# Will this change to a Trainium2 kernel pass its check?

The kernel runs 3 model parts in a row (gptneo, difft, gpt2xl) on the 8 cores of one Trainium2 chip. It is written with Tile and Bass and kept as a source tree under src/, which a build step joins into one file. The check builds it, runs it in the instruction-level simulator with the race detector on, and compares the outputs with a reference. The source before the change passes.

## The change

~~~diff
--- a/src/common/rows.py
+++ b/src/common/rows.py
@@ -14,7 +14,7 @@
 def complete(eng, k, n):
     for j in (n - 1, n):
         eng.wait_ge(k.s.gfree[j % G], j // G + 1)
-def turn(k, n, yT, width, ready, out, after=()):
+def turn(k, n, yT, width, ready, out, after=(), act=False):
     pe, s = k.pe, k.s
     p, chunks, tok = yT.shape
     pe.wait_ge(*ready)
@@ -26,11 +26,11 @@
         for j in range(here):
             last = pe.transpose(bank[:tok, j * p : j * p + p], yT[:, c0 + j, :], k.m.identb[:p, :p])
         last.then_inc(s.gfull[b], 1)
-        eng = k.dve if n % 2 else k.act
+        by_act = act or n % 2 == 0
+        eng, copy = (k.act, k.act.copy) if by_act else (k.dve, k.dve.tensor_copy)
         for pair in after:
             eng.wait_ge(*pair)
         eng.wait_ge(s.gfull[b], n // G + 1)
-        copy = eng.tensor_copy if n % 2 else eng.copy
         if width == RUNS:
             n_el = min(here * p, width - c0 * p)
             last = copy(out=out[:tok, c0 * p : c0 * p + n_el], in_=bank[:tok, :n_el])
@@ -43,9 +43,9 @@
     return n
 def collected(k, j):
     return ((k.m.yrow, []), (k.m.yrow, [(k.s.txy, exchange.ENGINES)]), (k.m.yrow3, []), (k.m.yrow2, []))[j]
-def prepare(k, at, n, j, yT, e):
+def prepare(k, at, n, j, yT, e, act=False):
     out, after = collected(k, j)
-    n = turn(k, n, yT, k.rows[j].shape[2], (k.s.ex_v, 10 * (e + 1)), out[:], after)
+    n = turn(k, n, yT, k.rows[j].shape[2], (k.s.ex_v, 10 * (e + 1)), out[:], after, act)
     at["y", j] = n - 1
     return n
 def publish(k, at, n, j, yT):
--- a/src/common/softmax.py
+++ b/src/common/softmax.py
@@ -1,11 +1,13 @@
 from src.common.ctx import ACT, ALU, AX
-def exps(k, pe, v, x, out, scale, mx, nm, rs, free):
-    dve, act, w = k.dve, k.act, out[0].shape[1]
-    for h in range(len(out)):
+def maxima(k, pe, v, heads, w, scale, mx, nm):
+    dve = k.dve
+    for h in range(heads):
         dve.wait_ge(pe[0], pe[1] + 1 + h)
         dve.reduce_max(out=mx[:, h : h + 1], in_=k.bank[4 + h][:, :w], axis=AX.X).then_inc(v[0], 1)
-    dve.wait_ge(v[0], v[1] + len(out))
+    dve.wait_ge(v[0], v[1] + heads)
     dve.tensor_scalar(out=nm, in0=mx, scalar1=-scale, scalar2=None, op0=ALU.mult).then_inc(v[0], 1)
+def exps(k, v, x, out, scale, nm, rs, free):
+    act, w = k.act, out[0].shape[1]
     act.wait_ge(v[0], v[1] + len(out) + 1)
     for pair in free:
         act.wait_ge(*pair)
--- a/src/difft/attn.py
+++ b/src/difft/attn.py
@@ -9,16 +9,18 @@
 def scores(k, at, n, i):
     m, s, pe = k.m, k.s, k.pe
     w = (i + 1) * 128
-    p, st, q, q0 = double(k, "d_p", i), stats(k, i), single(k, "d_q", i), i * 128 if i else 0
+    st, q, q0 = stats(k, i), single(k, "d_q", i), i * 128 if i else 0
     pe.wait_ge(s.rt_v, 4 * (GROUP_OF[i] + 1))
     pe.wait_ge(s.ds_x, 2 * i)
     for hh in range(H):
         out = k.bank[4 + hh]
         pe.matmul(out[:, :w], q[:, hh, q0 : q0 + 128], m.d_k[:, hh, :w], start=True, stop=False)
         pe.matmul(out[:, w - 128 : w], m.identb[:], m.maskd[:], start=False, stop=True).then_inc(s.ds_pe, 1)
+    softmax.maxima(k, (s.ds_pe, 2 * i), (s.ds_v, 3 * i), H, w, SCALE, st("mx"), st("nm"))
+def exps(k, at, n, i):
+    s, st, p = k.s, stats(k, i), double(k, "d_p", i)
     free = [(s.dw_pe, i - 1)] if i >= 2 else []
-    out = [p[:, hh, :w] for hh in range(H)]
-    softmax.exps(k, (s.ds_pe, 2 * i), (s.ds_v, 3 * i), s.ds_x, out, SCALE, st("mx"), st("nm"), st("rs"), free)
+    softmax.exps(k, (s.ds_v, 3 * i), s.ds_x, [p[:, hh, : (i + 1) * 128] for hh in range(H)], SCALE, st("nm"), st("rs"), free)
 def weights(k, at, n, i):
     m, s, dve = k.m, k.s, k.dve
     dg, st = double(k, "d_dg", i), stats(k, i)
--- a/src/gpt2xl/enter.py
+++ b/src/gpt2xl/enter.py
@@ -5,7 +5,7 @@
 from src.order import E
 def send(k, at, n):
     m, s = k.m, k.s
-    n = rows.turn(k, n, m.y1T[:, :, :16], 1536, (s.ex_v, own.DVE * (E["e0"] + 1)), m.xo)
+    n = rows.turn(k, n, m.y1T[:, :, :16], 1536, (s.ex_v, own.DVE * (E["e0"] + 1)), m.xo, act=True)
     rows.complete(k.pool, k, n - 1)
     k.pool.remote_dma_broadcast_einops(m.x3[:, :1536], m.xo[:], s.ag_x, s.txx, repeat="R p f -> S (R p) f")
     return n
--- a/src/gpt2xl/exchange.py
+++ b/src/gpt2xl/exchange.py
@@ -5,6 +5,7 @@
 def attn_fold(k, at, n):
     m, s = k.m, k.s
     e, q, x = E["x0"], Q["x0"], m.x_own[:]
+    k.dve.wait_ge(s.ex_v, own.DVE * e)
     k.dve.memset(own.shaped(m.ex_ta, P, C, A)[HALF:, C - 1, :], 0.0)
     ps = own.fold(k, e, (s.a2a_x0, exchange.SENDERS), [m.x_recv[:]], m.sel6, D, C, A)
     own.add(k, e, x, ps, x)
--- a/src/gpt2xl/plan.py
+++ b/src/gpt2xl/plan.py
@@ -70,7 +70,7 @@
 def first_keys(k, gate):
     return cache(k, "k", "x_k0", (0, PAIRS // 2), gate)
 def other_keys(k, gate):
-    return cache(k, "k", "x_k1", (PAIRS // 2, PAIRS), [*gate, (k.s.ag_x, 16)])
+    return cache(k, "k", "x_k1", (PAIRS // 2, PAIRS), gate)
 def value_load(k, gate):
     return cache(k, "v", "x_v", (0, PAIRS), gate)
 def up_load(k):
--- a/src/gptneo/attn.py
+++ b/src/gptneo/attn.py
@@ -18,8 +18,8 @@
         if nk == 3:
             pe.matmul(out[:, :128], m.identb[:], m.maskf[:], start=False, stop=False)
         pe.matmul(out[:, w - 128 : w], m.identb[:], m.maskd[:], start=False, stop=True).then_inc(s.at_pe, 1)
-    out = [m.p[:, hh, :w] for hh in range(H)]
-    softmax.exps(k, (s.at_pe, 3 * t), (s.at_v, 7 * t), s.at_x, out, SCALE, m.mx[:], m.nm[:], m.rs[:], [])
+    softmax.maxima(k, (s.at_pe, 3 * t), (s.at_v, 7 * t), H, w, SCALE, m.mx[:], m.nm[:])
+    softmax.exps(k, (s.at_v, 7 * t), s.at_x, [m.p[:, hh, :w] for hh in range(H)], SCALE, m.nm[:], m.rs[:], [])
 def weights(k, at, n, t):
     m, s, pe, dve = k.m, k.s, k.pe, k.dve
     nk = span(t)[1]
--- a/src/schedule.py
+++ b/src/schedule.py
@@ -90,7 +90,7 @@
     )
     n = go(
         k, at, n, (own.fetch,), (dprep.cut,), (dprep.tables,), (dqkv.heads, 0, Q), (dqkv.heads, 0, KK), (dqkv.turn, 0, Q), (dqkv.values, 0),
-        (dqkv.turn, 0, KK), down(1, 0), (dattn.scores, 0), down(1, 1), (dattn.weights, 0), (dattn.turn, 0), down(1, 2), (dattn.mix, 0),
+        (dqkv.turn, 0, KK), down(1, 0), (dattn.scores, 0), (dattn.exps, 0), down(1, 1), (dattn.weights, 0), (dattn.turn, 0), down(1, 2), (dattn.mix, 0),
         down(1, 3), (dattn.out, 0), down(1, 4), (doproj.tile, 0), down(1, 5), down(1, 6), down(1, 7), (dex.attn_fold, 0), down(2, 0),
         (dex.attn_norm, 0, False), *(down(2, u) for u in range(1, 4)), (dex.enter_fold, 1),
     )
@@ -104,27 +104,27 @@
     keys = lambda *us: [(xkeys.turn, u) for u in us]
     n = go(
         k, at, n, *up(0, 0), *up(0, 1), *up(0, 2), *up(0, 3), (own.fetch,), (dqkv.heads, 1, Q), (dqkv.heads, 1, KK), (neo_out.last,),
-        (dqkv.turn, 1, Q), (dqkv.heads, 2, Q), (dqkv.turn, 1, KK), (rows.prepare, 0, k.m.y0T[:], E["d3"]), (dqkv.heads, 2, KK),
-        (dqkv.values, 1), (rows.publish, 0, k.m.y0T[:]), (dqkv.turn, 2, Q), (dqkv.values, 2), (load, xplan.first_keys, ("dv", 2)),
-        (dqkv.turn, 2, KK),
+        (dqkv.turn, 1, Q), (dqkv.heads, 2, Q), (dqkv.turn, 1, KK), (dqkv.heads, 2, KK), (dqkv.values, 1), (dqkv.turn, 2, Q), (dqkv.values, 2),
+        (load, xplan.first_keys, ("dv", 2)), (dqkv.turn, 2, KK),
     )
     n = go(
-        k, at, n, (dattn.scores, 1), down(0, 0), down(0, 1), (dattn.weights, 1), down(0, 2), (dattn.turn, 1), (dattn.scores, 2), (dattn.mix, 1),
-        (dattn.weights, 2), (dattn.out, 1), (dattn.turn, 2), (doproj.tile, 1), (dattn.mix, 2), (dex.fold_out, 0), (dattn.scores, 3),
-        (dattn.out, 2), (xenter.send,), (doproj.tile, 2), (dattn.weights, 3), *keys(0, 1), (dattn.turn, 3), *keys(2), (dattn.mix, 3),
-        (dex.attn_fold, 1), (dattn.out, 3), (dex.attn_norm, 1, False), (doproj.tile, 3), (load, xplan.other_keys, ("do", 3)),
+        k, at, n, (dattn.scores, 1), (dattn.exps, 1), down(0, 0), down(0, 1), (dattn.weights, 1), down(0, 2), (dattn.turn, 1), (dattn.scores, 2),
+        (dattn.mix, 1), (dattn.exps, 2), (rows.prepare, 0, k.m.y0T[:], E["d3"], True), (dattn.out, 1), (dattn.weights, 2), (doproj.tile, 1),
+        (rows.publish, 0, k.m.y0T[:]), (dattn.turn, 2), (dattn.scores, 3), (dattn.mix, 2), (dattn.exps, 3), (dex.fold_out, 0), (xenter.send,),
+        (dattn.out, 2), (dattn.weights, 3), (doproj.tile, 2), (dattn.turn, 3), *keys(0), (dattn.mix, 3), *keys(1, 2), (dattn.out, 3),
+        (xenter.norm, False), (doproj.tile, 3), (load, xplan.other_keys, ("do", 3)),
     )
     n = go(
-        k, at, n, (xenter.norm, False), *keys(3, 4, 5), (xenter.pick,), (dex.attn_fold, 2), (xqkv.project,), (dex.attn_norm, 2, False),
-        (rows.arrived, 0), (xenter.own_rows,), (load, xplan.value_load, ("xq",)), *keys(*range(6, 12)), (xattn.scores,), part(1, 0),
-        (xattn.rows,), (load, xplan.up_load), (xattn.softmax,), part(1, 1), gate(1, 0), part(1, 2), gate(1, 1), (xattn.spread,), part(1, 3),
-        gate(1, 2), gate(1, 3), (xattn.mix,), (load_by_act, xplan.down_loads),
+        k, at, n, *keys(3, 4, 5), (dex.attn_fold, 1), (xenter.pick,), (dex.attn_norm, 1, False), (xqkv.project,), (rows.arrived, 0),
+        (xenter.own_rows,), (load, xplan.value_load, ("xq",)), *keys(*range(6, 12)), (xattn.scores,), part(1, 0), (xattn.rows,),
+        (load, xplan.up_load), (xattn.softmax,), part(1, 1), gate(1, 0), gate(1, 1), part(1, 2), (xattn.spread,), part(1, 3), (xattn.mix,),
+        (load_by_act, xplan.down_loads), gate(1, 2), gate(1, 3),
     )
     return go(
-        k, at, n, down(1, 0), (xblocks.oproj,), (own.fetch,), *(down(1, u) for u in range(1, 6)), part(2, 0), part(2, 1), (xex.attn_fold,),
-        part(2, 2), (xex.attn_centre,), part(2, 3), (xex.attn_norm,), *(gate(2, c) for c in range(4)),
-        (dex.fold_out, 1), (rows.prepare, 1, k.m.y1T[:, :, :48], E["e1"]), (rows.publish, 1, k.m.y1T[:, :, :48]), (rows.arrived, 1), (xblocks.up,),
-        *(down(2, u) for u in range(3)),
+        k, at, n, (xblocks.oproj,), (own.fetch,), (dex.attn_fold, 2), down(1, 0), (dex.attn_norm, 2, False), *(down(1, u) for u in range(1, 6)),
+        (xex.attn_fold,), part(2, 0), (xex.attn_centre,), part(2, 1), (xex.attn_norm,), gate(2, 0), gate(2, 1), *up(2, 2), *up(2, 3),
+        (dex.fold_out, 1), (rows.prepare, 1, k.m.y1T[:, :, :48], E["e1"]), (rows.publish, 1, k.m.y1T[:, :, :48]), (rows.arrived, 1),
+        (xblocks.up,), *(down(2, u) for u in range(3)),
     )
 def gpt2xl(k, at, n):
     last, y2 = k.m.y1T[:, :, 48:], k.m.y2T[:]
~~~

## Review

The change moves steps in src/schedule.py, splits softmax.exps and drops the ag_x gate of other_keys. How does go in src/schedule.py call each step?

~~~text
$ cat -n src/schedule.py | sed -n '1,80p'
1	from src import layout, sections
2	from src.common import consts, own, rows, stream
3	from src.common.ctx import G
4	from src.difft import attn as dattn
5	from src.difft import exchange as dex
6	from src.difft import ffn as dffn
7	from src.difft import oproj as doproj
8	from src.difft import plan as dplan
9	from src.difft import prep as dprep
10	from src.difft import qkv as dqkv
11	from src.gpt2xl import attn as xattn
12	from src.gpt2xl import blocks as xblocks
13	from src.gpt2xl import enter as xenter
14	from src.gpt2xl import exchange as xex
15	from src.gpt2xl import keys as xkeys
16	from src.gpt2xl import plan as xplan
17	from src.gpt2xl import qkv as xqkv
18	from src.gptneo import attn, exchange, ffn, norm_in, oproj, own_in, plan, qkv
19	from src.gptneo import config as neo
20	from src.gptneo import out as neo_out
21	from src.loads import J
22	from src.order import E
23	Q, KK = 0, 1
24	def run(k):
25	    layout.take(k)
26	    with sections.section(k):
27	        at = {}
28	        n = front(k, at)
29	        n = feed(k, at, n)
30	        n = difft(k, at, n)
31	        gpt2xl(k, at, n)
32	        sections.finish(k)
33	    sections.store(k)
34	def go(k, at, n, *steps):
35	    for step, *args in steps:
36	        after = step(k, at, n, *args)
37	        n = n if after is None else after
38	    return n
39	def load(k, at, n, make, *slots):
40	    stream.issue(k, J, make(k, *([(k.s.gfull[at[j] % G], at[j] // G + 1)] for j in slots)))
41	def load_by_act(k, at, n, make):
42	    stream.issue(k, J, make(k), k.act)
43	def front(k, at):
44	    by_act, first, rest = plan.loads(k, consts.loads(k))
45	    stream.issue(k, J, by_act, k.act)
46	    stream.issue(k, J, first)
47	    k.pid = k.sp.partition_id()
48	    ours, small = dplan.small(k)
49	    stream.issue(k, J, rest(ours, small + xplan.small(k)))
50	    k.act.preload_act_table_set(own.TABLE)
51	    consts.fill(k)
52	    n = go(k, at, 0, (norm_in.stats, 0))
53	    consts.build(k)
54	    n = go(k, at, n, (norm_in.scale, 0), (consts.first,), (norm_in.turn, 0, 0), (norm_in.stats, 1), (norm_in.turn, 0, 1))
55	    for t in range(neo.T):
56	        steps = [
57	            (norm_in.stats, t + 1), (qkv.queries, t), (attn.scores, t - 1), (norm_in.scale, t + 1), (qkv.keys, t), (norm_in.turn, t + 1, 0),
58	            (attn.weights, t - 1), (qkv.values, t), (attn.mix, t - 1), (norm_in.turn, t + 1, 1), (oproj.tile, t - 1),
59	        ]
60	        steps = [s for s in steps if 0 <= s[1] < neo.T]
61	        if t == 0:
62	            steps = steps[1:]
63	        if t == 1:
64	            steps.insert(2, (consts.settle, 0))
65	        if t == 2:
66	            steps += [(consts.vectors, 0)]
67	        if t == 3:
68	            steps = [
69	                (norm_in.stats, 4), (qkv.queries, 3), (consts.settle, 1), (attn.scores, 2), (own_in.load, 0), (norm_in.scale, 4), (qkv.keys, 3),
70	                (own_in.load, 1), (norm_in.turn, 4, 0), (attn.weights, 2), (exchange.attn_fold, 0), (qkv.values, 3), (attn.mix, 2),
71	                (exchange.attn_centre, 0), (norm_in.turn, 4, 1), (oproj.tile, 2), *((consts.vectors, i) for i in range(1, 6)), (consts.settle, 2),
72	            ]
73	        if t == 4:
74	            steps = [
75	                (exchange.attn_norm, 0, False), (attn.scores, 3), (qkv.queries, 4), (qkv.keys, 4), (attn.weights, 3), (attn.scores, 4),
76	                (attn.mix, 3), (qkv.values, 4), (oproj.tile, 3), (attn.weights, 4),
77	            ]
78	        n = go(k, at, n, *steps)
79	    return n
80	def feed(k, at, n):
~~~

src/schedule.py lines 34-38 show that go calls each step in list order and threads the bank counter n through. The order of stages must match indices E and Q. What are E and Q in src/order.py?

~~~text
$ grep -rnE . src/order.py
1:ROWS = ("o0", "o1", "o2", "d0", "p0", "d1", "d2", "d3", "e0", "p1", "p2", "x0", "e1", "e2", "x1")
2:E = {name: i for i, name in enumerate(ROWS)}
3:Q = {name: i for i, name in enumerate(r for r in ROWS if r[0] != "e" and r not in ("d3", "x1"))}
~~~

The xenter steps moved in order. What do send, norm, pick and own_rows in src/gpt2xl/enter.py wait for and touch?

~~~text
$ cat -n src/gpt2xl/enter.py | sed -n '1,54p'
1	from src.common import exchange, own, rownorm, rows
2	from src.common.chunks import chunk
3	from src.common.ctx import ALU, G
4	from src.gpt2xl.config import A, B, B_A, B_O, C, D, G_A, P
5	from src.order import E
6	def send(k, at, n):
7	    m, s = k.m, k.s
8	    n = rows.turn(k, n, m.y1T[:, :, :16], 1536, (s.ex_v, own.DVE * (E["e0"] + 1)), m.xo)
9	    rows.complete(k.pool, k, n - 1)
10	    k.pool.remote_dma_broadcast_einops(m.x3[:, :1536], m.xo[:], s.ag_x, s.txx, repeat="R p f -> S (R p) f")
11	    return n
12	def norm(k, at, n, load):
13	    m, s, dve = k.m, k.s, k.dve
14	    for pad in (m.x3[:, D:], m.x3n[:, D:], m.x_recv[:, D:], m.qd[:]):
15	        last = dve.memset(pad, 0.0)
16	    last.then_inc(s.q_v, 1)
17	    dve.wait_ge(s.ag_x, exchange.SENDERS)
18	    dve.tensor_copy(out=m.x3[:, 1536:D], in_=m.x3[:, :64]).then_inc(s.in_v, 1)
19	    dve.wait_ge(s.in_v, 1)
20	    if load:
21	        own.fetch(k, at, n)
22	    rownorm.stats(k, m.x3[:, :D], m.x_bn, m.x_mv[:], m.x_ln[:], m.x_rs[:], (s.in_v, 1), (s.in_a, 0))
23	    dve.wait_ge(s.in_a, 2)
24	    dve.tensor_scalar(
25	        out=m.x3n[:, :D], in0=m.x3[:, :D], scalar1=m.x_mv[:, 0:1], scalar2=m.x_rs[:, 0:1], op0=ALU.subtract, op1=ALU.mult
26	    ).then_inc(s.in_v, 1)
27	def pick(k, at, n):
28	    m, s, pe, dve = k.m, k.s, k.pe, k.dve
29	    cols = lambda first, c: m.vc3[:, first : first + c].unsqueeze(2).to_broadcast([P, c, B])
30	    pe.wait_ge(s.in_v, 4)
31	    for half, c0 in enumerate((0, 8)):
32	        b, here = n % G, min(8, C - c0)
33	        pe.wait_ge(s.gfree[b], n // G)
34	        for j in range(here):
35	            last = pe.matmul(k.bank[b][:, j * B : j * B + B], chunk(m.x3n[:], D, c0 + j), m.selx, start=True, stop=True)
36	        last.then_inc(s.gfull[b], 1)
37	        dve.wait_ge(s.gfull[b], n // G + 1)
38	        dve.wait_ge(s.in_v, 4 + half)
39	        ps = k.bank[b][:, : here * B].rearrange("p (c t) -> p c t", c=here)
40	        dve.tensor_tensor(out=m.x_ta[:, :here], in0=ps, in1=cols(G_A + c0, here), op=ALU.mult).then_inc(s.gfree[b], 1)
41	        dve.wait_ge(s.gfree[b], n // G + 1)
42	        dve.tensor_tensor(out=m.x_h[:, c0 : c0 + here, :], in0=m.x_ta[:, :here], in1=cols(B_A + c0, here), op=ALU.add).then_inc(s.in_v, 1)
43	        n += 1
44	    return n
45	def own_rows(k, at, n):
46	    m, s, pe, dve, b = k.m, k.s, k.pe, k.dve, n % G
47	    pe.wait_ge(s.gfree[b], n // G)
48	    for c in range(C):
49	        last = pe.matmul(k.bank[b][:, c * A : c * A + A], chunk(m.x3[:], D, c), m.selown[:], start=True, stop=True)
50	    last.then_inc(s.gfull[b], 1)
51	    dve.wait_ge(s.gfull[b], n // G + 1)
52	    bias = m.vc3[:, B_O : B_O + C].unsqueeze(2).to_broadcast([P, C, A])
53	    dve.tensor_tensor(out=m.x_own[:], in0=k.bank[b][:, : C * A].rearrange("p (c t) -> p c t", c=C), in1=bias, op=ALU.add).then_inc(s.gfree[b], 1)
54	    return n + 1
~~~

src/gpt2xl/enter.py showed that send fills m.xo and broadcasts into m.x3 with ag_x, and src/order.py that the new order keeps p1, p2 and x0 in index order. The hazards are shared bytes and the dropped ag_x gate. Where does src/layout.py place the tiles?

~~~text
$ cat -n src/layout.py | sed -n '1,55p'
1	from src.common import arena, consts, sems
2	from src.common.ctx import BF16, F32
3	from src.difft import config as dif
4	from src.difft import plan as dplan
5	from src.gpt2xl import config as xl
6	from src.gpt2xl import plan as xplan
7	from src.gptneo import config as neo
8	from src.gptneo import plan as nplan
9	def take(k):
10	    sems.take(k)
11	    place(k)
12	    arena.banks(k)
13	    consts.views(k)
14	def place(k):
15	    k.base = (k.nc.sbuf_usable_end - k.nc.sbuf_bytes_remaining + 31) // 32 * 32
16	    part = arena.row(
17	        k, 0,
18	        ("cb", [128, consts.COLS], BF16), ("ident", [128, 128], F32), ("hsel", [128, 2], F32), ("half", [128, 2], F32), ("ones", [128, 128], F32),
19	        ("eps", [128, 1], F32), ("vc1", [128, neo.VECS], F32), ("vc2", [128, dif.VECS], F32), ("vc3", [xl.P, xl.VECS], F32),
20	        ("vc4", [128, xl.VECS4], F32), ("vc5", [xl.LAST, 1], F32), ("lamc", [dif.E, 4], F32), ("lamp", [dif.E, 2], F32), ("lame", [128, 2], F32),
21	        ("cutv", [128, 2], F32), ("x_core", [128, 8], F32), ("selown", [128, xl.A], BF16), ("x3", [128, xl.WIDE], BF16),
22	        ("ex_sq", [128, 512], F32), ("ex_ta", [128, 512], F32), ("ex_st", [128, 32], F32), ("ex_mm", [128, 32], F32),
23	        ("ex_ln", [128, 32], F32), ("ex_rs", [128, 32], F32), ("hown0", [128, 512], BF16), ("hown1", [128, 512], BF16),
24	        ("res", [128, neo.C, neo.T * neo.A], F32), ("y0T", [128, neo.C, neo.T * neo.A], BF16),
25	    )
26	    recv = arena.row(k, part, ("part0", [128, 2, 2048], BF16), ("part1", [128, 2, 2048], BF16))
27	    arena.row(k, part, ("cst", [128, consts.COLS], F32))
28	    arena.row(
29	        k, recv + 16384,
30	        ("vb1", [128, neo.B_UP], BF16), ("vrow1", [neo.M, 128], BF16), ("vb2", [128, dif.VECS], BF16), ("lamr", [4, dif.E], BF16),
31	        ("vrow3", [xl.VECS, xl.P], BF16), ("vrow4", [xl.VECS4, 128], BF16), ("vrow5", [1, xl.LAST], BF16),
32	    )
33	    gather = arena.row(k, recv, ("recv", [128, 5, 2048], BF16))
34	    arena.row(k, recv + 1024, ("d_recv", [128, 5, dif.D], BF16))
35	    arena.row(k, recv + 16384, ("x_recv", [xl.B, xl.WIDE], BF16))
36	    front = arena.row(
37	        k, gather, ("hT0", [128, 8, 16, 32], BF16), ("hT1", [128, 8, 16, 32], BF16), ("hT2", [128, 8, 16, 16], BF16), ("hid0", [128, 8, 2, 128], BF16)
38	    )
39	    arena.row(k, gather + 12288, ("xrow", [80, 2048], BF16))
40	    arena.row(k, gather + 4096, ("d_h0", [128, 8, 12, 16], BF16))
41	    dplan.third(k, gather)
42	    xplan.weights(k, gather + 4096, gather)
43	    arena.row(k, gather + 8192, ("yrow2", [xl.A, 2048], BF16))
44	    arena.row(k, gather + 16384, ("yrow3", [16, dif.D], BF16))
45	    arena.row(k, gather + 8192, ("d_h1", [128, 8, 12, 32], BF16))
46	    arena.row(k, gather + 16384, ("d_h2", [128, 8, 12, 16], BF16))
47	    arena.row(k, front - 4096, ("d_hid", [128, 4, 2, 128], BF16))
48	    up = nplan.front(k, front)
49	    qkv = dplan.attention(k, front)
50	    out = qkv + 24576
51	    down, end = nplan.ffn(k, up, up + 32768, out)
52	    dplan.extra(k, out + 6144)
53	    ends = [dplan.gates(k, up) - down, dplan.work(k, down) - end, xplan.matrices(k, front, qkv, out) - up, xplan.work(k, down + 12800) - end]
54	    print("layout", end, k.nc.sbuf_usable_end - k.base - end, ends)
55	    assert max(ends) <= 0
~~~

Loads by xplan decide the dropped ag_x gate. What gates and tiles do first_keys, other_keys, value_load and up_load use in src/gpt2xl/plan.py?

~~~text
$ cat -n src/gpt2xl/plan.py | sed -n '1,80p'
1	import numpy as np
2	from concourse import bass
3	from src.common import arena
4	from src.common.ctx import BF16, F32
5	from src.common.stream import Load
6	from src.gpt2xl.config import A, B, C, COLS, D, E, H, HALF, HID, HP, LAST, M, P, PAIRS, STEP, VECS4, WIDE
7	def core_table():
8	    t = np.zeros((8, 128, 8), np.float32)
9	    for r in range(8):
10	        for i in range(A):
11	            t[r, 2 * (A * r + i) + 1, i] = 1
12	        t[r, :, A] = r == 7
13	    return t.reshape(8 * 128, 8)
14	def matrices(k, keys, qkv, out):
15	    arena.row(k, keys, ("x_k", [128, PAIRS * 4, 128], BF16))
16	    arena.row(k, qkv, ("x_wq", [P, C, COLS], BF16), ("x_wk", [P, C, COLS], BF16), ("x_wv", [P, C, COLS], BF16))
17	    arena.row(k, qkv, ("x_v", [128, PAIRS * 4, 128], BF16))
18	    arena.row(k, keys, ("x_up", [P, C, HID], BF16))
19	    arena.row(k, qkv, ("x_dn", [128, M, D], BF16))
20	    return arena.row(k, out, ("x_wo", [128, HP, D], BF16), ("yrow", [80, 2048], BF16))
21	def work(k, at):
22	    at = arena.row(k, at, ("xo", [16, 1536], BF16))
23	    return arena.row(
24	        k, at,
25	        ("x_ta", [128, 8, B], F32), ("x3n", [128, WIDE], BF16), ("x_h", [P, C, B], BF16), ("x_bn", [128, 4, 6], F32), ("x_mv", [128, 2], F32),
26	        ("x_ln", [128, 1], F32), ("x_rs", [128, 1], F32), ("x_own", [P, C, A], F32), ("x_qkv", [128, 6, B], F32),
27	        ("qd", [128, B, H, 2], BF16), ("kd", [128, HP, B], F32), ("x_s", [128, PAIRS * 8], F32), ("x_x", [128, H, B], BF16),
28	        *((f"x_{v}", [PAIRS, 2 * H], F32) for v in ("mx", "m2", "nm", "r", "t", "es", "den", "ri", "psf")),
29	        ("x_tv", [128, HP, B], F32), ("x_mix", [128, HP, B], BF16), ("x_h2", [P, 8, C, A], BF16),
30	        ("x_pre", [128, M, B], F32), ("x_hid", [128, M, B], BF16), ("y2T", [P, C, A], BF16),
31	    )
32	def weights(k, first, second):
33	    arena.row(k, first, ("ptd", [128, PAIRS, 4, 2, 2, H], BF16))
34	    arena.row(k, second, ("x_p", [PAIRS, 8, 2 * H, 16], BF16), ("x_psx", [PAIRS, 2 * H, E], BF16))
35	def small(k):
36	    i, m, cleared = k.ins, k.m, [(k.s.cst_p, 2)]
37	    vec = lambda v: i["gpt2xl_" + v]
38	    own = lambda v: vec(v)[bass.ds(k.pid * STEP, COLS)].rearrange("(c p) -> c p", p=128)
39	    return [
40	        Load("x_core", m.x_core[:], k.nc.inline_tensor(core_table(), name="core_table")[bass.ds(k.pid * 128, 128), :]),
41	        *(ld for j, v in enumerate(("g_a", "b_a", "b_o", "g_m", "b_m", "b_down")) for ld in (
42	            Load("x_" + v, m.vrow3[j * C : j * C + C - 1, :], vec(v)[: D - HALF].rearrange("(c p) -> c p", p=P), cleared),
43	            Load("x_" + v + "_4", m.vrow3[j * C + C - 1 : j * C + C, :HALF], vec(v)[D - HALF :].rearrange("(c p) -> c p", c=1), cleared))),
44	        *(Load("x_" + v, m.vrow4[2 * j : 2 * j + 2, :], own(v)) for j, v in enumerate(("b_q", "b_k", "b_v"))),
45	        Load("x_b_up", m.vrow4[6:VECS4, :], vec("b_up")[: HID - LAST].rearrange("(c p) -> c p", p=128)),
46	        Load("x_b_last", m.vrow5[:], vec("b_up")[HID - LAST :].rearrange("(c p) -> c p", c=1)),
47	    ]
48	def cache(k, name, as_, pairs, gate):
49	    lo, hi = pairs
50	    src = k.ins[f"gpt2xl_{name}_past"].rearrange("(j u) h s e -> u j h s e", u=2)
51	    dst = getattr(k.m, "x_" + name)[:, 4 * lo : 4 * hi, :].rearrange("p (j i) e -> p j (i e)", i=4)
52	    return [
53	        Load(f"{as_}{u}", dst[64 * u : 64 * u + 64], src[u][lo:hi, bass.ds(k.pid * 3, H), :, :].rearrange("j h (t r) e -> (h t) j (r e)", r=8), gate)
54	        for u in range(2)
55	    ]
56	def tailed(name, dst, src, gate):
57	    return [
58	        Load(name, dst[:, : C - 1, :], src[: D - HALF, :].rearrange("(c p) n -> p c n", p=P), gate),
59	        Load(name + "_4", dst[:HALF, C - 1, :], src[D - HALF :, :], gate)
60	    ]
61	def qkv_loads(k, names, gate):
62	    cols = bass.ds(k.pid * STEP, COLS)
63	    return [ld for n in names for ld in tailed("x_w" + n, getattr(k.m, "x_w" + n)[:], k.ins["gpt2xl_w_" + n][:, cols], gate)]
64	def query_loads(k, gate):
65	    return qkv_loads(k, "q", gate)
66	def other_loads(k):
67	    return qkv_loads(k, "kv", [(k.s.ag_i0, 16)])
68	def out_load(k, gate):
69	    return [Load("x_wo", k.m.x_wo[:], k.ins["gpt2xl_w_o"][bass.ds(k.pid * STEP, COLS), :].rearrange("(c p) n -> p c n", p=128), gate)]
70	def first_keys(k, gate):
71	    return cache(k, "k", "x_k0", (0, PAIRS // 2), gate)
72	def other_keys(k, gate):
73	    return cache(k, "k", "x_k1", (PAIRS // 2, PAIRS), [*gate, (k.s.ag_x, 16)])
74	def value_load(k, gate):
75	    return cache(k, "v", "x_v", (0, PAIRS), gate)
76	def up_load(k):
77	    return tailed("x_up", k.m.x_up[:], k.ins["gpt2xl_w_up"], [(k.s.xa_pe, 1)])
78	def down_loads(k):
79	    gate = [(k.s.xa_pe, 4)]
80	    down = k.ins["gpt2xl_w_down"]
~~~

src/layout.py placed many tiles over one another (yrow after x_wo at out, xo at down+12800, d_h1, ptd, d_recv, x_recv), and src/gpt2xl/plan.py put x_k at front. Where do gates, work, third, attention and extra in src/difft/plan.py lie, with sizes?

~~~text
$ cat -n src/difft/plan.py | sed -n '1,62p'
1	from src.common import arena
2	from src.common.ctx import BF16, F32
3	from src.common.stream import Load
4	from src.difft.config import C, D, E, H, M, T, V
5	def attention(k, at):
6	    return arena.row(
7	        k, at,
8	        ("d_wq", [128, C, H * E], BF16), ("d_wk", [128, C, H * E], BF16), ("d_wv", [128, C, V], BF16), ("d_wo", [E, H, D], BF16),
9	        ("cs", [E, 2, T * 128], BF16), ("d_k", [E, H, T * 128], BF16), ("d_v", [128, T, V], BF16),
10	        ("ghb", [128, V], F32), ("csr", [128, 2, T, 2, 48], BF16), ("ghr", [128, V], BF16),
11	    )
12	def gates(k, at):
13	    at = arena.row(k, at, ("d_gate", [128, C, M * 128], BF16), ("d_up", [128, C, M * 128], BF16))
14	    first = arena.row(
15	        k, at,
16	        ("hc_0", [128, C, 1, 128], BF16), ("qb_0", [E, 2, H, 128], BF16), ("rt1_0", [E, 256], BF16), ("rt2_0", [E, 256], BF16),
17	        ("d_p_0", [128, H, 128], BF16), ("d_dg_0", [128, H, 128], BF16), ("d_pT_0", [128, 1, 128], BF16), ("d_mixT_0", [E, H, 128], BF16),
18	        ("d_mix_0", [128, V], BF16), ("d_st_0", [128, 16], F32),
19	    )
20	    last = arena.row(
21	        k, at, ("rt1_1", [E, 512], BF16), ("rt2_1", [E, 512], BF16), ("qb_2", [E, 2, H, 128], BF16), ("y1T", [128, C, T * 16], BF16),
22	        ("sg0", [128, 256], F32), ("sg1", [128, 256], F32),
23	    )
24	    return max(first, last)
25	def extra(k, at):
26	    return arena.row(k, at, ("d_q_0", [E, H, 128], BF16), ("d_sq_0", [128, V], BF16))
27	def work(k, at):
28	    return arena.row(
29	        k, at,
30	        ("d_dn", [128, M, D], BF16), ("hc_1", [128, C, 2, 128], BF16), ("d_q_1", [E, H, T * 128], BF16), ("qb_1", [E, 2, H, 256], BF16),
31	        ("d_p_1", [128, H, 512], BF16), ("d_p_2", [128, H, 512], BF16), ("d_pT_1", [128, T, 128], BF16), ("d_sq_1", [128, V], BF16),
32	        ("d_mix_1", [128, V], BF16), ("d_mix_2", [128, V], BF16), ("d_mixT_1", [E, H, 128], BF16), ("d_mixT_2", [E, H, 128], BF16),
33	        ("d_st_1", [128, 16], F32), ("d_st_2", [128, 16], F32), ("d_dg_1", [128, H, 128], BF16), ("d_dg_2", [128, H, 128], BF16),
34	    )
35	def single(k, name, i):
36	    return getattr(k.m, f"{name}_{min(i, 1)}")
37	def third(k, at):
38	    return arena.row(k, at, ("hc_2", [128, C, 1, 128], BF16))
39	def own(k, name, g):
40	    return getattr(k.m, f"{name}_{g}")
41	def double(k, name, i):
42	    return getattr(k.m, f"{name}_{2 - i % 2 if i else 0}")
43	def small(k):
44	    i, m = k.ins, k.m
45	    col = lambda name, at: Load("d_" + name, m.vb2[:, at : at + C], i["difft_" + name].rearrange("(p c) -> p c", c=C))
46	    return [col("g_a", 0), col("g_m", C)], [Load("lam", m.lamr[:], i["difft_lam"][:, :])]
47	def matrix(k, name):
48	    return k.ins["difft_w_" + name].rearrange("(p c) n -> p c n", c=C)
49	def attention_loads(k, gate):
50	    i, m = k.ins, k.m
51	    gate = [*gate, (k.s.a2a_d0, 16)]
52	    turn = lambda name, j: Load(name, m.csr[:, j, :, 0, :], i["difft_" + name].rearrange("(t p) f -> p t f", p=128), gate)
53	    return [
54	        turn("cos", 0), turn("sin", 1),
55	        Load("g_h", m.ghr[:], i["difft_g_h"][:].partition_broadcast(128), gate),
56	        *(Load("d_w" + n, getattr(m, "d_w" + n)[:], matrix(k, n), gate, True) for n in "qkv"),
57	        Load("d_wo", m.d_wo[:], k.ins["difft_w_o"].rearrange("(c p) n -> p c n", p=E), gate),
58	    ]
59	def gate_loads(k, gate):
60	    return [Load("d_gate", k.m.d_gate[:], matrix(k, "mgate"), gate, True), Load("d_up", k.m.d_up[:], matrix(k, "mup"), gate, True)]
61	def down_load(k, gate):
62	    return [Load("d_dn", k.m.d_dn[:], k.ins["difft_w_mdown"].rearrange("(c p) n -> p c n", p=128), [*gate, (k.s.ag_i2, 16)])]
~~~

The overlaps in src/layout.py need sizes that depend on constants such as PAIRS, WIDE, COLS, HP and D. What values does src/gpt2xl/config.py give?

~~~text
$ grep -rnE '^[A-Z_0-9a-z, ]+ = |return|offset|def ' src/gpt2xl/config.py
2:B, D, P, C = 48, 1600, 128, 13
3:WIDE, HALF = C * P, D % P
4:H, E, HP = 4, 64, 2
5:COLS, STEP = H * E, 3 * E
6:PAIRS = B // 2
7:HID, M = 800, 7
8:LAST = HID - 128 * (M - 1)
9:A = 6
10:SCALE = 0.125
11:BLOCK = 400
12:SHARDS = {"gpt2xl_w_up": (None, ALL), "gpt2xl_b_up": (ALL,), "gpt2xl_w_down": (ALL, None)}
13:G_A, B_A, B_O, G_M, B_M, B_DOWN, VECS = 0, 13, 26, 39, 52, 65, 78
14:B_QKV, B_UP, VECS4 = 0, 6, 12
~~~

The sizes in src/layout.py also need the constants of difft. What does its config file set for GROUPS, A, C, D, H and T?

~~~text
$ grep -rnE . src/difft/config.py
1:from src.common.ctx import ALL
2:T, D, C = 4, 1536, 12
3:H, E, V = 2, 96, 192
4:M = 4
5:A = 16
6:SCALE = 0.102062073
7:GROUPS = ((0,), (1, 2), (3,))
8:GROUP_OF = (0, 1, 1, 2)
9:MIX_GAIN, CUT = 0.4, 0.6
10:SHARDS = {
11:    **{f"difft_w_{n}": (None, ALL) for n in ("q", "k", "v", "mgate", "mup")},
12:    "difft_w_o": (ALL, None), "difft_w_mdown": (ALL, None),
13:}
14:G_A, G_M, VECS = 0, 12, 24
~~~

src/layout.py gives the names of the tiles, not the users. Which tiles, banks, semaphores and engines do scores, weights, turn and mix in src/difft/attn.py use?

~~~text
$ cat -n src/difft/attn.py | sed -n '1,80p'
1	from src.common import softmax
2	from src.common.ctx import ACT, ALU, BF16, G
3	from src.difft.config import E, GROUP_OF, H, SCALE, V
4	from src.difft.plan import double, single
5	SMALL = {"mx": (0, 2), "nm": (2, 4), "rs": (4, 6), "ri": (6, 8), "ss": (8, 9), "ln": (9, 10), "rstd": (10, 11)}
6	def stats(k, i):
7	    t = double(k, "d_st", i)
8	    return lambda name: t[:, SMALL[name][0] : SMALL[name][1]]
9	def scores(k, at, n, i):
10	    m, s, pe = k.m, k.s, k.pe
11	    w = (i + 1) * 128
12	    p, st, q, q0 = double(k, "d_p", i), stats(k, i), single(k, "d_q", i), i * 128 if i else 0
13	    pe.wait_ge(s.rt_v, 4 * (GROUP_OF[i] + 1))
14	    pe.wait_ge(s.ds_x, 2 * i)
15	    for hh in range(H):
16	        out = k.bank[4 + hh]
17	        pe.matmul(out[:, :w], q[:, hh, q0 : q0 + 128], m.d_k[:, hh, :w], start=True, stop=False)
18	        pe.matmul(out[:, w - 128 : w], m.identb[:], m.maskd[:], start=False, stop=True).then_inc(s.ds_pe, 1)
19	    free = [(s.dw_pe, i - 1)] if i >= 2 else []
20	    out = [p[:, hh, :w] for hh in range(H)]
21	    softmax.exps(k, (s.ds_pe, 2 * i), (s.ds_v, 3 * i), s.ds_x, out, SCALE, st("mx"), st("nm"), st("rs"), free)
22	def weights(k, at, n, i):
23	    m, s, dve = k.m, k.s, k.dve
24	    dg, st = double(k, "d_dg", i), stats(k, i)
25	    dve.wait_ge(s.ds_x, 2 * i + 2)
26	    if i >= 2:
27	        dve.wait_ge(s.dw_pe, i - 1)
28	    dve.reciprocal(out=st("ri"), in_=st("rs")).then_inc(s.ds_w, 1)
29	    dve.wait_ge(s.ds_w, 3 * i + 1)
30	    for hh in range(H):
31	        dve.tensor_scalar(
32	            out=dg[:, hh, :], in0=m.identb[:], scalar1=st("ri")[:, hh : hh + 1], scalar2=m.cutv[:, hh : hh + 1], op0=ALU.mult, op1=ALU.mult
33	        ).then_inc(s.ds_w, 1)
34	def turn(k, at, n, i):
35	    s, pe, dve = k.s, k.pe, k.dve
36	    p, dg, dst = double(k, "d_p", i), double(k, "d_dg", i), single(k, "d_pT", i)
37	    pT = k.bank[6]
38	    pe.wait_ge(s.ds_w, 3 * i + 3)
39	    pe.wait_ge(s.dw_v, i)
40	    for j in range(i + 1):
41	        key = slice(j * 128, j * 128 + 128)
42	        for hh in range(H):
43	            last = pe.matmul(pT[:, key], p[:, hh, key], dg[:, hh, :], start=hh == 0, stop=hh == H - 1)
44	    last.then_inc(s.dw_pe, 1)
45	    dve.wait_ge(s.dw_pe, i + 1)
46	    if i:
47	        mix_1 = at["dm", i - 1]
48	        dve.wait_ge(s.gfull[mix_1 % G], mix_1 // G + 1)
49	    dve.tensor_copy(out=dst[:, : i + 1, :].rearrange("p j q -> p (j q)"), in_=pT[:, : (i + 1) * 128]).then_inc(s.dw_v, 1)
50	def mix(k, at, n, i):
51	    at["dm", i] = n
52	    nv = at["dv", GROUP_OF[i]]
53	    m, s, pe, act, dve = k.m, k.s, k.pe, k.act, k.dve
54	    b = n % G
55	    src, st = single(k, "d_pT", i), stats(k, i)
56	    pe.wait_ge(s.dw_v, i + 1)
57	    pe.wait_ge(s.gfree[nv % G], nv // G + 1)
58	    pe.wait_ge(s.gfree[b], n // G)
59	    out = k.bank[b][:, :V]
60	    for j in range(i + 1):
61	        last = pe.matmul(out, src[:, j, :], m.d_v[:, j, :], start=j == 0, stop=j == i)
62	    last.then_inc(s.gfull[b], 1)
63	    act.wait_ge(s.gfull[b], n // G + 1)
64	    act.wait_ge(s.dm_a, 3 * i)
65	    act.activation(out=single(k, "d_sq", i)[:], in_=out, func=ACT.Square, accum_out=st("ss")).then_inc(s.dm_a, 1)
66	    act.wait_ge(s.dm_a, 3 * i + 1)
67	    act.activation(out=st("ln"), in_=st("ss"), func=ACT.Ln, scale=1.0 / V, bias=m.eps[:, 0:1]).then_inc(s.dm_a, 1)
68	    act.wait_ge(s.dm_a, 3 * i + 2)
69	    if i:
70	        mix_1 = at["dm", i - 1]
71	        act.wait_ge(s.gfree[mix_1 % G], mix_1 // G + 1)
72	    act.activation(out=st("rstd"), in_=st("ln"), func=ACT.Exp, scale=-0.5).then_inc(s.dm_a, 1)
73	    dve.wait_ge(s.dm_a, 3 * i + 3)
74	    dve.scalar_tensor_tensor(
75	        out=double(k, "d_mix", i)[:], in0=out, scalar=st("rstd"), in1=m.ghb[:], op0=ALU.mult, op1=ALU.mult
76	    ).then_inc(s.gfree[b], 1)
77	    return n + 1
78	def out(k, at, n, i):
79	    at["dt", i] = n
80	    nmix = at["dm", i]
~~~

src/difft/attn.py shows exps gated on dw_pe when i >= 2, and the plan files give sizes. The gate of other_keys now rests on the slot recorded as do 3. Which bank does src/difft/oproj.py record there, and which send buffer and reads of d_wo precede it?

~~~text
$ cat -n src/difft/oproj.py | sed -n '1,24p'
1	from src.common import exchange, partial
2	from src.common.ctx import G
3	from src.common.stream import landed
4	from src.difft.config import D, GROUP_OF, GROUPS, H
5	from src.difft.exchange import send
6	from src.difft.plan import double
7	from src.loads import J
8	from src.order import E
9	def tile(k, at, n, i):
10	    m, s, pe = k.m, k.s, k.pe
11	    g, nout = GROUP_OF[i], at["dt", i]
12	    part = exchange.buffer(k, E[f"p{g}"])[0][:, i - GROUPS[g][0], :]
13	    after = exchange.free(k, E[f"p{g}"])
14	    mixT = double(k, "d_mixT", i)
15	    pe.wait_ge(s.gfree[nout % G], nout // G + 1)
16	    if i == 0:
17	        landed(pe, k, J["d_wo"])
18	    for cb in range(0, D, 512):
19	        cols = slice(cb, cb + 512)
20	        n = partial.product(k, n, [mixT[:, hh, :] for hh in range(H)], [m.d_wo[:, hh, cols] for hh in range(H)], part[:, cols], after)
21	    at["do", i] = n - 1
22	    if i == GROUPS[g][-1]:
23	        send(k, g, E[f"p{g}"], n - 1, getattr(s, f"a2a_p{g}"))
24	    return n
~~~

Do heads, turn and values in src/difft/qkv.py hold banks across steps?

~~~text
$ cat -n src/difft/qkv.py | sed -n '1,80p'
1	from src.common.ctx import ACT, ALU, G
2	from src.common.stream import landed
3	from src.difft.config import A, C, E, GROUPS, H, V
4	from src.difft.exchange import hT
5	from src.difft.plan import own, single
6	from src.loads import J
7	def span(g):
8	    return GROUPS[g][0], len(GROUPS[g]), len(GROUPS[g]) * 128
9	def heads(k, at, n, g, part):
10	    at["dh", g, part] = n
11	    m, s, pe, act = k.m, k.s, k.pe, k.act
12	    h = hT(k, g)
13	    w = span(g)[2]
14	    b, qb = n % G, own(k, "qb", g)
15	    pe.wait_ge(getattr(s, f"ag_i{g}"), 16)
16	    if g == 0:
17	        landed(pe, k, J[("d_wq", "d_wk")[part]])
18	    pe.wait_ge(s.gfree[b], n // G)
19	    for hh in range(H):
20	        out = k.bank[b][:E, hh * w : hh * w + w].rearrange("p (r t) -> p r t", r=8)
21	        for c in range(C):
22	            last = pe.matmul(out, (m.d_wq, m.d_wk)[part][:, c, hh * E : hh * E + E], h[:, :, c, :], start=c == 0, stop=c == C - 1)
23	    last.then_inc(s.gfull[b], 1)
24	    act.wait_ge(s.gfull[b], n // G + 1)
25	    for hh in range(H):
26	        last = act.activation(
27	            out=qb[:, part, hh, :w].rearrange("p (t r a) -> p r t a", r=8, a=A),
28	            in_=k.bank[b][:E, hh * w : hh * w + w].rearrange("p (r t a) -> p r t a", r=8, a=A), func=ACT.Copy,
29	        )
30	    last.then_inc(s.gfree[b], 1)
31	    return n + 1
32	def values(k, at, n, g):
33	    at["dv", g] = n
34	    m, s, pe, dve, pool = k.m, k.s, k.pe, k.dve, k.pool
35	    h = hT(k, g)
36	    t0, nt, _ = span(g)
37	    b, hc = n % G, own(k, "hc", g)
38	    pool.wait_ge(getattr(s, f"ag_i{g}"), 16)
39	    read = at["dn", 3] if g else at["up", 2]
40	    pool.wait_ge(s.gfull[read % G], read // G + 1)
41	    for i in range(nt):
42	        pool.tensor_copy(
43	            out=hc[:, :, i, :].rearrange("p c (r a) -> p c r a", r=8), in_=h[:, :, :, i * A : i * A + A].rearrange("p r c a -> p c r a")
44	        ).then_inc(s.hc, 1)
45	    if g == 0:
46	        landed(pe, k, J["d_wv"])
47	    pe.wait_ge(s.gfree[b], n // G)
48	    for i in range(nt):
49	        pe.wait_ge(s.hc, t0 + i + 1)
50	        for c in range(C):
51	            last = pe.matmul(k.bank[b][:, i * V : i * V + V], hc[:, c, i, :], m.d_wv[:, c, :], start=c == 0, stop=c == C - 1)
52	    last.then_inc(s.gfull[b], 1)
53	    dve.wait_ge(s.gfull[b], n // G + 1)
54	    dve.tensor_copy(out=m.d_v[:, t0 : t0 + nt, :].rearrange("p t e -> p (t e)"), in_=k.bank[b][:, : nt * V]).then_inc(s.gfree[b], 1)
55	    return n + 1
56	def turn(k, at, n, g, part):
57	    m, s, pe, dve = k.m, k.s, k.pe, k.dve
58	    nh = at["dh", g, part]
59	    t0, _, w = span(g)
60	    tok = slice(t0 * 128, t0 * 128 + w)
61	    b, r = nh % G, n % G
62	    count = 4 * g + 2 * part
63	    x = own(k, "qb", g)[:, part, :, :w]
64	    out = (single(k, "d_q", g), m.d_k)[part][:, :, tok]
65	    pe.wait_ge(s.gfree[b], nh // G + 1)
66	    pe.wait_ge(s.gfree[r], n // G)
67	    swapped = k.bank[r][:E, : H * w].rearrange("p (h t) -> p h t", h=H)
68	    pe.matmul(swapped, m.rot, x, start=True, stop=True).then_inc(s.gfull[r], 1)
69	    over_h = lambda f: m.cs[:, f, tok].unsqueeze(1).to_broadcast([E, H, w])
70	    t1, t2 = (y[:, : H * w].rearrange("p (h t) -> p h t", h=H) for y in (single(k, "rt1", g), single(k, "rt2", g)))
71	    if count == 0:
72	        dve.wait_ge(s.tab_v, 3)
73	    dve.wait_ge(s.gfree[b], nh // G + 1)
74	    dve.wait_ge(s.rt_v, count)
75	    dve.tensor_tensor(out=t1, in0=x, in1=over_h(0), op=ALU.mult).then_inc(s.rt_v, 1)
76	    dve.wait_ge(s.gfull[r], n // G + 1)
77	    dve.tensor_tensor(out=t2, in0=swapped, in1=over_h(1), op=ALU.mult).then_inc(s.gfree[r], 1)
78	    dve.wait_ge(s.rt_v, count + 1)
79	    dve.wait_ge(s.gfree[r], n // G + 1)
80	    dve.tensor_tensor(out=out, in0=t1, in1=t2, op=ALU.add).then_inc(s.rt_v, 1)
~~~

src/difft/qkv.py frees each bank in its own step. The memset of ex_ta gains a wait on ex_v at DVE times e. src/common/own.py decides when ex_v reaches DVE times e+1. Which engine makes the last reads of ex_ta in apply and scaled before that count?

~~~text
$ cat -n src/common/own.py | sed -n '80,97p'
80	def apply(k, e, q, h, p, chunks, bias):
81	    s, dve, m = k.s, k.dve, k.m
82	    n = h.shape[2]
83	    tb = shaped(m.ex_sq, p, chunks, n)
84	    dve.wait_ge(s.ex_g, q + 1)
85	    dve.wait_ge(s.ex_a, NORM * q + 3)
86	    dve.tensor_tensor(
87	        out=tb, in0=shaped(m.ex_ta, p, chunks, n), in1=m.ex_rs[:p, :n].unsqueeze(1).to_broadcast([p, chunks, n]), op=ALU.mult
88	    ).then_inc(s.ex_v, 2)
89	    dve.wait_ge(s.ex_v, DVE * e + 7)
90	    dve.tensor_tensor(out=h, in0=tb, in1=bias.unsqueeze(2).to_broadcast([p, chunks, n]), op=ALU.add).then_inc(s.ex_v, 3)
91	def scaled(k, e, q, h, p, chunks):
92	    s, m = k.s, k.m
93	    n = h.shape[2]
94	    ta = shaped(m.ex_ta, p, chunks, n)
95	    k.dve.wait_ge(s.ex_g, q + 1)
96	    k.dve.wait_ge(s.ex_a, NORM * q + 3)
97	    k.dve.tensor_tensor(out=h, in0=ta, in1=m.ex_rs[:p, :n].unsqueeze(1).to_broadcast([p, chunks, n]), op=ALU.mult).then_inc(s.ex_v, 8)
~~~

src/common/own.py ends ex_ta use on DVE before the count 10(e+1). other_keys keeps its do 3 gate. No hazard examined fires on the read lines. Does the check of the changed kernel agree?

## Verdict

1. The change splits exps from scores, delays prepare 0, p1 and p2, advances xenter.norm and oproj, and drops the ag_x gate.
2. Stage order e0, p1, p2, x0, e1 still matches src/order.py, so ex_v counts hold. The ex_ta memset now waits for 110, reached by p2's scaled (own.py 97).
3. ag_x: x_k1 covers front+12288 to 24576, over d_wv, d_wo, cs, d_k and part of d_v. Gate do 3 is the last PE product of doproj.tile 3 (oproj.py 21). PE precedes it with scores 3 and mix 3, and rt_v 12 closes the DVE reads of cs.
4. Early norm: qd (down+23648 to 24416) overlaps d_p_1 (22528 to 24576). DVE's dw_pe wait in turn 3 orders it. x3n overlaps d_q_1, closed by ds_pe in maxima 3.
5. Softmax: scores 3 waits ds_x 6. exps 3 waits dw_pe 2, so d_p_1 and d_st_1 are free.
6. The waits read in the moved steps refer to the same or earlier steps, so no cycle appears.
7. send's ACT copies follow PE's hc_1 reads.
8. The heaviest risk, step 3, is closed. Unread, among others: arena rounding, the J table and partial.py, which likely change nothing.

Forecast: passes.

## The check

~~~text
tile_stack_gptneo_difft_gpt2xl.py: 44 modules, 1907 lines
Relative error of output 0 in the simulator: 4.185e-03
Relative error of output 1 in the simulator: 6.129e-03
Relative error of output 2 in the simulator: 7.354e-03
1 passed
~~~

## What the pass rests on

The changed kernel passed, as expected. With ag_x gone, the load of x_k1 rests on the gate passed to other_keys. Which lines of src/ now build and call that load, and does any carry a second gate?

~~~text
$ grep -rnE 'other_keys|x_k1|first_keys' src
src/schedule.py:108:        (load, xplan.first_keys, ("dv", 2)), (dqkv.turn, 2, KK),
src/schedule.py:115:        (xenter.norm, False), (doproj.tile, 3), (load, xplan.other_keys, ("do", 3)),
src/loads.py:9:    "x_wo", "x_k00", "x_k01", "x_k10", "x_k11", "x_v0", "x_v1", "x_up", "x_up_4", "x_dn", "x_dl",
src/gpt2xl/plan.py:70:def first_keys(k, gate):
src/gpt2xl/plan.py:72:def other_keys(k, gate):
src/gpt2xl/plan.py:73:    return cache(k, "k", "x_k1", (PAIRS // 2, PAIRS), gate)
~~~

The grep showed src/gpt2xl/plan.py line 73 building x_k1 with the caller's gate alone, and src/schedule.py line 115 passing do 3. Does the kernel fail when line 73 passes an empty gate?

After the change, the do 3 gate is the one explicit gate left on the loads x_k10 and x_k11. It holds the SP queue until PE has finished the last product of doproj.tile 3, because x_k1 (front+12288 to front+24576) lies over d_wo, cs, d_k and part of d_v. Without it SP goes on right after first_keys, whose gate is the gfull count of the PE product in dqkv.values 2, and the load overwrites these tiles while DVE and PE still use them in dqkv.turn and the dattn and doproj steps.

~~~diff
--- a/src/gpt2xl/plan.py
+++ b/src/gpt2xl/plan.py
@@ -70,7 +70,7 @@
 def first_keys(k, gate):
     return cache(k, "k", "x_k0", (0, PAIRS // 2), gate)
 def other_keys(k, gate):
-    return cache(k, "k", "x_k1", (PAIRS // 2, PAIRS), gate)
+    return cache(k, "k", "x_k1", (PAIRS // 2, PAIRS), [])
 def value_load(k, gate):
     return cache(k, "v", "x_v", (0, PAIRS), gate)
 def up_load(k):
~~~

Data race: the race detector should raise RaceCondition between the DMA writes of x_k10 or x_k11 and accesses by PE or DVE to d_wo, cs, d_k or d_v.

~~~text
tile_stack_gptneo_difft_gpt2xl.py: 44 modules, 1907 lines
E   concourse.bass_interp.WorkerRaceCondition: Worker process crashed during simulation: 1 (exit code 1), 2 (exit code 1), 3 (exit code 1), 4 (exit code 1), 5 (exit code 1), 6 (exit code 1), 7 (exit code 1), 8 (exit code 1)
E   Worker 1 raised bass_rust.RaceCondition: Single-core race (core 0)
E   WRITE(timed_kernel/x_k_225) without proper synchronization with prior op READ(timed_kernel/d_v_181) which is PE instruction #1720, but this WRITE is only synchronized with PE instructions through #1658. The current op is SDMA packets on HWDGE queue of SP (qSPDynamicHW) engines 0,1,2,3,4,5,6,7,8,9,10,11,12,13,14,15 (#61 on engine 0).
E   Prior Instruction I-3623 :  PE Matmult wait:S[gfree1]>=29 out=[dt.float32@psum_set+512:[[4096, 128], [1, 192]]] in=[dt.bfloat16@timed_kernel/d_v_181_set:[[768, 128], [1, 192]], dt.bfloat16@timed_kernel/d_pT_1_215_set:[[512, 128], [1, 128]]] start_tensor_calc=True stop_tensor_calc=False tile_size=(128, 128) tile_position=(0, 0)  layer=timed_kernel
E   Current Instruction I-3828 :  SP DMACopy out=[dt.bfloat16@timed_kernel/x_k_225_set+6144:[[12288, 64], [512, 12], [1, 512]], R64[SP_bcreg0_lo:SP_bcreg0_hi]] in=[dt.bfloat16@gpt2xl_k_past_set:R[SP_tmp_6837][[512, 64], [409600, 12], [1, 512]], R64[SP_bcreg0_lo:SP_bcreg0_hi]] queue=qSPDynamicHW mode=Copy oob_is_err=True cce_op=AluOpType.bypass single_packet=False ant_dge_precooked=False  update:S[ld7]+=16 layer=timed_kernel
E   Prior READ AP: PhysicalAccessPattern(ap=[[768, 128], [1, 192]], offset=0, dtype=dt.bfloat16, dynamic_ap_info=None, memref='timed_kernel/d_v_181', memsetref='timed_kernel/d_v_181_set', shape_register=None, bass_ap=None)
E   Current WRITE AP: PhysicalAccessPattern(ap=[[12288, 64], [512, 12], [1, 512]], offset=6144, dtype=dt.bfloat16, dynamic_ap_info=None, memref='timed_kernel/x_k_225', memsetref='timed_kernel/x_k_225_set', shape_register=None, bass_ap=None)
E   Shadow view of prior READ:1112
E   Shadow view of current WRITE:1467
E   Prior Instruction Traceback:
E     File "test_sim_stack_gptneo_difft_gpt2xl.py", line 1161, in test_tile_stack_gptneo_difft_gpt2xl
E       _rtest()
E     File "test_sim_stack_gptneo_difft_gpt2xl.py", line 867, in test_tile_stack_gptneo_difft_gpt2xl
E       _ret = tile_stack_gptneo_difft_gpt2xl_kernel(tc, ins, outs)
E     File "src/main.py:9, in tile_stack_gptneo_difft_gpt2xl_kernel
E       schedule__run(common_ctx__Ctx(tc, ins, outs))
E     File "src/schedule.py:30, in schedule__run
E       n = schedule__difft(k, at, n)
E     File "src/schedule.py:110, in schedule__difft
E       n = schedule__go(
E     File "src/schedule.py:36, in schedule__go
E       after = step(k, at, n, *args)
E     File "src/difft/attn.py:63, in difft_attn__mix
E       last = pe.matmul(out, src[:, j, :], m.d_v[:, j, :], start=j == 0, stop=j == i)
E   Current Instruction Traceback:
E     File "test_sim_stack_gptneo_difft_gpt2xl.py", line 1161, in test_tile_stack_gptneo_difft_gpt2xl
E       _rtest()
E     File "test_sim_stack_gptneo_difft_gpt2xl.py", line 867, in test_tile_stack_gptneo_difft_gpt2xl
E       _ret = tile_stack_gptneo_difft_gpt2xl_kernel(tc, ins, outs)
E     File "src/main.py:9, in tile_stack_gptneo_difft_gpt2xl_kernel
E       schedule__run(common_ctx__Ctx(tc, ins, outs))
E     File "src/schedule.py:30, in schedule__run
E       n = schedule__difft(k, at, n)
E     File "src/schedule.py:110, in schedule__difft
E       n = schedule__go(
E     File "src/schedule.py:36, in schedule__go
E       after = step(k, at, n, *args)
E     File "src/schedule.py:40, in schedule__load
E       common_stream__issue(k, loads__J, make(k, *([(k.s.gfull[at[j] % common_ctx__G], at[j] // common_ctx__G + 1)] for j in slots)))
E     File "src/common/stream.py:14, in common_stream__issue
E       eng.dma_start(out=ld.dst, in_=ld.src, max_dma_last_dim=common_stream__RUN if ld.long else None).then_inc(k.s.ld[j % common_stream__RING], 16)
E   caused by RuntimeError: in instruction I-3828: OpDebugInfo(OpDebugInfoData { op_name: None, tensorizer_id: None, filename: Some("tile_stack_gptneo_difft_gpt2xl.py"), lineno: Some(69), bass_funcname: Some("common_stream__issue"), kernel_name: Some("test_tile_stack_gptneo_difft_gpt2xl:timed_kernel"), 
E   (The other workers' errors are in this exception's `raised`, and on stderr.)
1 failed
~~~

## Why

In src/gpt2xl/plan.py, other_keys loads the second half of tile x_k. src/layout.py places x_k over the difft attention tiles, d_v among them. With the ag_x wait gone, the SP queue still waits on the gfull count of slot do 3, the last product of doproj.tile 3, which PE issues after dattn.mix 3. The changed kernel passed. Emptying that gate brought a RaceCondition on worker 1: the load's write to x_k against a PE read of d_v in dattn.mix. These runs do not isolate the reordered steps, the softmax split or the ex_ta wait. In these runs, the load into the second half of x_k held where its gate named doproj.tile 3, and raced with d_v where it had no gate.

Read before the verdict: src/schedule.py:1-80, src/gpt2xl/enter.py:1-54, src/layout.py:1-55, src/gpt2xl/plan.py:1-80, src/difft/plan.py:1-62, src/difft/attn.py:1-80, src/difft/oproj.py:1-24, src/difft/qkv.py:1-80, src/common/own.py:80-97.
